# Will this change to a Trainium2 kernel pass its check?

The kernel runs 3 model parts in a row (ast, sdxl, stablelm) on the 8 cores of one Trainium2 chip. It is written with Tile and Bass and kept as a source tree under src/, which a build step joins into one file. The check builds it, runs it in the instruction-level simulator with the race detector on, and compares the outputs with a reference. The source before the change passes.

## The change

~~~diff
--- a/src/sdxl/cross_attention.py
+++ b/src/sdxl/cross_attention.py
@@ -123,7 +123,7 @@
     queries(k, p, lambda: marks.extend([scores(k, p, 0), scores(k, p, 1)]))
     k.stream.window(52)
     k.pe.wait(nc.scalar, k.pe.at)
-    warm = lambda n: k.warm(n, k.arena.banks[1])
+    warm = lambda n, bank=1: k.warm(n, k.arena.banks[bank])
     rows.append(maxima(k, p, 0, marks[1]))
     marks += [scores(k, p, 2), scores(k, p, 3)]
     done.append(probs(k, p, 0, rows[0]))
@@ -135,22 +135,21 @@
     divided = [values(k, p, 0, done[0])]
     rows.append(maxima(k, p, 2, marks[4]))
     warm(1)
-    done.append(probs(k, p, 2, rows[2]))
-    warm(2)
-    divided.append(values(k, p, 1, done[1]))
-    turn(k, p, 0, divided[0])
-    divided.append(values(k, p, 2, done[2]))
     k.loaded("sdxl_b_co", nc.tensor)
     bias, banks = p.wide_of("b_co"), k.arena.banks[0:4]
     cols = [slice(at, at + n) for _, _, at, n in PIECES]
     start = lambda n: seed(k, banks[n], bias[:, cols[n]], (0, p.x[:, cols[n]]))
-    seeds = [start(0)]
-    warm(1)
+    seeds = [start(0), start(1)]
+    done.append(probs(k, p, 2, rows[2]))
+    warm(1, 7)
+    divided.append(values(k, p, 1, done[1]))
+    turn(k, p, 0, divided[0])
+    seeds.append(start(2))
+    divided.append(values(k, p, 2, done[2]))
+    seeds.append(start(3))
+    warm(1, 7)
     turn(k, p, 1, divided[1])
-    seeds += [start(1), start(2)]
-    k.warm(1, k.arena.banks[5])
-    turn(k, p, 2, divided[2])
-    seeds.append(start(3))
     nc.scalar.preload_act_table(ACTF.Gelu_apprx_tanh)
-    project(k, p, "sdxl_co", p.mix_in, PIECES, banks, seeds, [(range(CHUNKS), None)], ready=p.turned)
+    phases, last = [(range(4), None), (range(4, CHUNKS), None)], lambda: turn(k, p, 2, divided[2])
+    project(k, p, "sdxl_co", p.mix_in, PIECES, banks, seeds, phases, meanwhile=last, ready=p.turned)
 
--- a/src/stablelm/heads.py
+++ b/src/stablelm/heads.py
@@ -1,63 +1,71 @@
 from src.common.chip import ARMS, rank_of
 from src.common.dims import ALU, BF16, DIE, HEAD, P
 from src.common.exchange import ENGINES
-from src.stablelm.config import LOCAL, PAIRS, PART, XN_CHUNKS
+from src.stablelm.config import LOCAL, OWN, PAIRS, PART, XN_CHUNKS
 from src.stablelm.weights import NAMES, scaled
 def bias_of(p, name, b):
     n = PAIRS * NAMES.index(name) + b
     return p.bias[:, n : n + 1]
-def project(k, p, name, bank, b):
+def project(k, p, name, bank, b, slots=slice(0, DIE), at=0):
     nc = k.nc
-    bank.claim(nc.tensor)
+    if slots.start == 0 and at == 0:
+        bank.claim(nc.tensor)
     for tally, mark in p.scaled[name]:
         tally.wait(nc.tensor, mark)
-    out = bank.ap[:, :LOCAL].rearrange("p (r n) -> p r n", r=DIE)
+    a, z = (at + OWN * s for s in (slots.start, slots.stop))
+    out = bank.ap[:, a:z].rearrange("p (r n) -> p r n", n=OWN)
     for c in range(XN_CHUNKS):
         w = scaled(k, p, name, c)
-        ins = nc.tensor.matmul(out, lhsT=w[:, b * P : (b + 1) * P], rhs=p.hT_all[:, :, c, :], start=c == 0, stop=c == XN_CHUNKS - 1)
+        ins = nc.tensor.matmul(out, lhsT=w[:, b * P : (b + 1) * P], rhs=p.hT_all[:, slots, c, :], start=c == 0, stop=c == XN_CHUNKS - 1)
     m = k.pe.tick(ins)
-    if b == PAIRS - 1:
+    if b == PAIRS - 1 and slots.stop == DIE:
         for i in range(2):
             k.stream.release(f"lm_{name}{i}", m)
     return m
 def qkv(k, p):
     nc, banks = k.nc, k.arena.banks
     k.dve.wait(nc.vector, p.bias_mark)
-    for tally, mark in (p.h_own, p.got["lm_h"]):
+    for tally, mark in (p.h_own, p.got["lm_pair"]):
         tally.wait(nc.tensor, mark)
-    lag = None
+    places = {"k": banks[3:5], "v": banks[6:8]}
+    own, others = slice(0, DIE // 2), slice(DIE // 2, DIE)
+    def blocks(name, n, slots):
+        for b in range(2 * n, 2 * n + 2):
+            m = project(k, p, name, places[name][n], b, slots, b % 2 * LOCAL)
+        return m
+    for name in "kv":
+        for n in range(2):
+            blocks(name, n, own)
+    tally, mark = p.got["lm_h"]
+    tally.wait(nc.tensor, mark)
+    lags = []
+    for n in range(2):
+        m = blocks("k", n, others)
+        if lags:
+            unite(k, p, *lags.pop(0))
+        lags += [spin(k, p, "k", b, places["k"][n], m, b % 2 * LOCAL) for b in range(2 * n, 2 * n + 2)]
+        bank = places["v"][n]
+        k.pe.wait(nc.scalar, blocks("v", n, others))
+        k.act.tick(nc.scalar.copy(p.vT[:, 2 * n : 2 * n + 2, :].rearrange("p b n -> p (b n)"), bank.ap[:, : 2 * LOCAL]))
+        bank.give(k.act)
+        unite(k, p, *lags.pop(0))
+    v_mark, (lag,) = k.act.at, lags
     for b in range(PAIRS):
-        turned = spin(k, p, "k", b, banks[b % 2])
-        if lag:
-            unite(k, p, *lag)
+        turned = spin(k, p, "q", b, banks[b % 2], project(k, p, "q", banks[b % 2], b))
+        unite(k, p, *lag)
         lag = turned
-    for b in range(PAIRS):
-        bank = banks[4 + b % 2]
-        k.pe.wait(nc.scalar, project(k, p, "v", bank, b))
-        k.act.tick(nc.scalar.copy(p.vT[:, b, :], bank.ap[:, :LOCAL]))
-        bank.give(k.act)
-        if lag:
-            unite(k, p, *lag)
-            lag = None
+        if b == 0:
             far(k, p, "lm_K", p.K[0:HEAD], p.K_far[0:HEAD])
-    v_mark = k.act.at
-    for b in range(PAIRS):
-        turned = spin(k, p, "q", b, banks[b % 2])
-        if b == 0:
             turn_values(k, p, v_mark)
             far(k, p, "lm_V", p.V[:PART], p.V_far[:PART])
-        if lag:
-            unite(k, p, *lag)
-        lag = turned
     p.lag = lag
-def spin(k, p, name, b, bank):
+def spin(k, p, name, b, bank, mark, at=0):
     V, n = k.nc.vector, len(p.united)
-    m = project(k, p, name, bank, b)
-    k.pe.wait(V, m)
+    k.pe.wait(V, mark)
     if n > 1:
         k.pe.wait(V, p.united[n - 2])
     for out, factor in zip(p.turns[n % 2], (p.cos, p.sin)):
-        k.dve.tick(V.scalar_tensor_tensor(out[:], bank.ap[:, :LOCAL], bias_of(p, name, b), factor[:], ALU.add, ALU.mult))
+        k.dve.tick(V.scalar_tensor_tensor(out[:], bank.ap[:, at : at + LOCAL], bias_of(p, name, b), factor[:], ALU.add, ALU.mult))
     bank.give(k.dve)
     p.united.append(0)
     return name, b, n, k.dve.at
@@ -69,10 +77,16 @@
     p.united[n] = k.pe.tick(nc.tensor.matmul(bank.ap[:, :LOCAL], lhsT=p.tables[:, :P], rhs=with_sin[:], start=False, stop=True))
     k.pe.wait(nc.scalar, k.pe.at)
     out = p.K if name == "k" else p.Q
+    for arm in nc.scalar.switch_core_id(n=ARMS):
+        for side in range(2):
+            rows = slice(side * HEAD, (side + 1) * HEAD)
+            dst, src = (t.rearrange("p (a n) -> p a n", a=2) for t in (out[:HEAD, 2 * b + side, :], bank.ap[rows, :LOCAL]))
+            nc.scalar.copy(dst[:, ::-1] if second_pair(arm) else dst, src).then_inc(k.act.sem, 1)
     for side in range(2):
-        rows = slice(side * HEAD, (side + 1) * HEAD)
-        p.turned[name, 2 * b + side] = k.act.tick(nc.scalar.copy(out[:HEAD, 2 * b + side, :], bank.ap[rows, :LOCAL]))
+        p.turned[name, 2 * b + side] = k.act.expect(1)
     bank.give(k.act)
+def second_pair(arm):
+    return rank_of(arm) % DIE >= DIE // 2
 def turn_values(k, p, mark):
     nc, banks = k.nc, k.arena.banks
     k.act.wait(nc.tensor, mark)
@@ -83,8 +97,11 @@
         for b in range(PAIRS):
             ins = nc.tensor.transpose(out[:, b * P : (b + 1) * P], p.vT[:, b, c * PART : (c + 1) * PART], k.ident[:])
         k.pe.wait(eng, k.pe.tick(ins))
-        dst, src = p.V[:PART, c, :, :HEAD], out[:, : PAIRS * P].rearrange("r (h e) -> r h e", e=HEAD)
-        tally.tick(nc.vector.tensor_copy(dst, src) if eng is nc.vector else nc.scalar.copy(dst, src))
+        src = out[:, : PAIRS * P].rearrange("r (h e) -> r h e", e=HEAD)
+        for arm in eng.switch_core_id(n=ARMS):
+            dst = p.V[:PART, 1 - c if second_pair(arm) else c, :, :HEAD]
+            (nc.vector.tensor_copy(dst, src) if eng is nc.vector else nc.scalar.copy(dst, src)).then_inc(tally.sem, 1)
+        tally.expect(1)
         bank.give(tally)
 def far(k, p, name, src, dst):
     pool, ex = k.nc.gpsimd, k.exchange
--- a/src/stablelm/inputs.py
+++ b/src/stablelm/inputs.py
@@ -4,6 +4,8 @@
 from src.common.norm import layer_norm
 from src.stablelm.config import EPS, OWN, OWN_COLS, Y_WIDTH
 BANKS = ((0, 5, False), (5, 10, True))
+def slot(me, rank):
+    return (rank % DIE) ^ (me % DIE & 2)
 def share(k, p, filler):
     nc, ex = k.nc, k.exchange
     odd = slice(1, 96, 2)
@@ -12,13 +14,14 @@
         tally.wait(nc.gpsimd, tally.at)
     flat = lambda t: t.rearrange("p c n -> p (c n)")
     for d in range(1, DIE):
-        ex.send("lm_h", lambda me, to: [(flat(p.hT[:]), flat(p.hT_all[:, me % DIE]))], distances=(d,))
+        ex.send("lm_h" if d > 1 else "lm_pair", lambda me, to: [(flat(p.hT[:]), flat(p.hT_all[:, slot(to, me)]))], distances=(d,))
     k.dve.wait(nc.scalar, k.dve.at)
     k.act.wait(nc.scalar, k.act.at)
     for arm in nc.scalar.switch_core_id(n=ARMS):
-        nc.scalar.copy(flat(p.hT_all[:, rank_of(arm) % DIE]), flat(p.hT[:])).then_inc(k.act.sem, 1)
+        nc.scalar.copy(flat(p.hT_all[:, slot(rank_of(arm), rank_of(arm))]), flat(p.hT[:])).then_inc(k.act.sem, 1)
     p.h_own = k.act, k.act.expect(1)
-    p.got["lm_h"] = ex.got("lm_h")
+    for name in ("lm_pair", "lm_h"):
+        p.got[name] = ex.got(name)
 def residual(k, p):
     nc, ex = k.nc, k.exchange
     pick = k.ident[: 2 * OWN, 1 : 2 * OWN : 2]
--- a/src/stablelm/layer.py
+++ b/src/stablelm/layer.py
@@ -51,7 +51,7 @@
         fold(k, p, "q", c)
     p.scaled["q"] = [(k.dve, k.dve.at), (k.act, k.act.at)]
     add_biases(k, p, bank)
-    k.warm(7, k.arena.banks[3])
+    k.warm(3, k.arena.banks[4])
 def project(k, p):
     k.stream.window(17, k.exchange.left("lm_h"))
     for pt in p.PT:
~~~

## Review

The diff adds a send name lm_pair, reorders hT_all into slots by slot(me, rank), and has unite and turn_values swap the halves back for the second pair when they store Q, K and V. This look asks where hT_all, lm_pair, lm_h, K_far and V_far are placed, sent, awaited and read in src/.

~~~text
$ grep -rnE 'hT_all|lm_pair|"lm_h"|K_far|V_far|lm_K|lm_V|p\.V\b|p\.K\b|p\.vT|p\.lag|p\.hT\b' src
src/sdxl/plan.py:54:        self.hT_all = a.shared("hT_all", [P, 4, CHUNKS, OWN], BF16)
src/common/arena.py:56:    hT_all=(49920, 7680),
src/common/arena.py:67:    lm_K=(5888, 3072),
src/common/arena.py:68:    lm_V=(8960, 2112),
src/common/arena.py:69:    lm_K_far=(11520, 3072),
src/common/arena.py:70:    lm_V_far=(14592, 2112),
src/common/mlp.py:15:    buffer = p.hT_all if buffer is None else buffer
src/common/mlp.py:56:                bank.ap[:, :OWN], lhsT=weights(k, c, names[i], m, j), rhs=p.hT_all[:, 0, j, :], start=n == 0, stop=n == len(p.h_ready) - 1
src/common/mlp.py:84:                            rhs=p.hT_all[:, slots[0] : slots[-1] + 1, j, :],
src/common/attend.py:39:        self.Q, self.K, self.V, self.mixT, self.PT, self.mixn = p.Q, p.K, p.V, p.mixT, p.PT, p.mixn
src/common/qkv.py:41:                send(k, p, "k0", far_plan(slice(0, 1), K=p.K), (k.dve,))
src/common/qkv.py:48:    send(k, p, "k", far_plan(slice(1, units), K=p.K))
src/common/qkv.py:81:        dst = p.K[0:HEAD, 0, u, :] if name == "k" else p.Q[0:HEAD, u * UNIT : (u + 1) * UNIT]
src/common/qkv.py:126:        k.act.tick(nc.scalar.copy(p.V[:, 0, n, 0:units, 0:HEAD], out.rearrange("p (u e) -> p u e", u=units)))
src/common/qkv.py:129:        k.exchange.send("v", far_plan(slice(0, units), V=p.V, chunk=n), distances=(DIE,))
src/ast/layer.py:11:    clear_qk(k, p.Q, p.K, p.V, slice(0, HEADS.units))
src/ast/layer.py:21:        ones_row(k, p.K, slice(0, HEADS.units), cleared)
src/ast/layer.py:25:        clear_qk(k, p.Q, p.K, p.V, rest)
src/ast/layer.py:26:        ones_row(k, p.K, rest, k.dve.at, by_pool=True)
src/ast/plan.py:64:        self.hTq = self.hT_all = a.shared("ast_hT", [P, DIE, CHUNKS, OWN], BF16)
src/stablelm/layer.py:13:    for t in (p.Q, p.K, p.K_far):
src/stablelm/layer.py:15:    for t in (p.K, p.K_far):
src/stablelm/layer.py:18:    pool(lambda: nc.gpsimd.memset(p.V[:], 1.0))
src/stablelm/layer.py:19:    pool(lambda: nc.gpsimd.memset(p.V_far[PART:P], 0.0))
src/stablelm/layer.py:23:            for n, (t, value) in enumerate(((p.K_far[PART : PART + 1], NEVER), (p.K_far[0:HEAD], 0.0), (p.V_far[:PART], 0.0))):
src/stablelm/layer.py:56:    k.stream.window(17, k.exchange.left("lm_h"))
src/stablelm/inputs.py:10:    layer_norm(k, p.y1, EPS, BANKS, None, None, out=p.hT, cols=odd, again=3, filler=filler)
src/stablelm/inputs.py:15:        ex.send("lm_h", lambda me, to: [(flat(p.hT[:]), flat(p.hT_all[:, me % DIE]))], distances=(d,))
src/stablelm/inputs.py:19:        nc.scalar.copy(flat(p.hT_all[:, rank_of(arm) % DIE]), flat(p.hT[:])).then_inc(k.act.sem, 1)
src/stablelm/inputs.py:21:    p.got["lm_h"] = ex.got("lm_h")
src/stablelm/plan.py:36:        self.hT_all = a.shared("lm_hT", [P, DIE, XN_CHUNKS, OWN], BF16)
src/stablelm/plan.py:39:        self.K_far, self.V_far = a.shared("lm_K_far", [P, HEADS, LOCAL], BF16), a.shared("lm_V_far", [P, 2, HEADS, HEAD + 2], BF16)
src/stablelm/plan.py:40:        self.K, self.Q = (a.shared(n, [P, HEADS, LOCAL], BF16) for n in ("lm_K", "lm_Q"))
src/stablelm/plan.py:41:        self.V = a.shared("lm_V", [P, 2, HEADS, HEAD + 2], BF16)
src/stablelm/attention.py:11:    nc.tensor.matmul(bank.ap[:PART, :near], lhsT=q, rhs=p.K[:, h, :near], start=True, stop=False)
src/stablelm/attention.py:13:    tally, mark = p.got["lm_K"]
src/stablelm/attention.py:15:    ins = nc.tensor.matmul(bank.ap[:PART, near : near + LOCAL], lhsT=q, rhs=p.K_far[:, h, :], start=True, stop=True)
src/stablelm/attention.py:37:    nc.tensor.matmul(near.ap[:PART, :LOCAL], lhsT=p.K[:, h, :PART], rhs=q, start=True, stop=False)
src/stablelm/attention.py:40:    nc.tensor.matmul(last, lhsT=p.K[:, h, PART:], rhs=q[:, PART:], start=True, stop=False)
src/stablelm/attention.py:49:        ins = nc.tensor.matmul(far.ap[:PART, c * LOCAL : (c + 1) * LOCAL], lhsT=p.K_far[:, h, c * PART : (c + 1) * PART], rhs=q, start=True, stop=True)
(52 lines in all)
~~~

The grep placed lm_hT at src/stablelm/plan.py line 36 as DIE slots, showed a lm_h window at src/stablelm/layer.py line 56, and listed attention readers of p.K; it did not show how exchanges count. This look follows hT_all into the plan: which tiles and constants are declared there?

~~~text
$ cat -n src/stablelm/plan.py | sed -n '20,99p'
20	            t[m - ROTARY, m] = 1.0
21	        t[e % ROTARY if e < 2 * ROTARY else ROTARY, P + m] = 1.0
22	    return t
23	class Plan:
24	    def __init__(self, k, sdxl):
25	        a = k.arena
26	        self.got, self.y1 = sdxl.got, sdxl.y1
27	        self.cols = self.columns(k)
28	        self.tables = a.kept("lm_tables", [P, 2 * P], BF16)
29	        self.cos, self.sin = a.kept("lm_cos", [P, LOCAL], BF16), a.kept("lm_sin", [P, LOCAL], BF16)
30	        self.masks = a.kept("lm_masks", [P, 2, P], BF16)
31	        self.hT = a.kept("hT", [P, XN_CHUNKS, OWN], BF16, tag="lm_hT_own")
32	        self.shift, self.bias = a.kept("lm_shift", [P, CHUNKS], BF16), a.kept("nmcT", [P, 3 * PAIRS], F32, tag="lm_bias")
33	        self.bias_marks, self.times = {}, {}
34	        self.wv = a.shared("lm_wv", [P, XN_CHUNKS, OWN_COLS], BF16)
35	        self.wk, self.wk_last = a.kept("wide", [P, XN_CHUNKS - 1, OWN_COLS], BF16, tag="lm_wk"), a.kept("onehot", [P, OWN_COLS], BF16, tag="lm_wk9")
36	        self.hT_all = a.shared("lm_hT", [P, DIE, XN_CHUNKS, OWN], BF16)
37	        self.xres = a.shared("lm_xres", [P, 2, OWN_COLS], BF16)
38	        self.mix_all = a.shared("lm_mix_all", [P, DIE, PAIRS, LOCAL], BF16)
39	        self.K_far, self.V_far = a.shared("lm_K_far", [P, HEADS, LOCAL], BF16), a.shared("lm_V_far", [P, 2, HEADS, HEAD + 2], BF16)
40	        self.K, self.Q = (a.shared(n, [P, HEADS, LOCAL], BF16) for n in ("lm_K", "lm_Q"))
41	        self.V = a.shared("lm_V", [P, 2, HEADS, HEAD + 2], BF16)
42	        self.turns = [(a.shared(f"lm_cos{i}", [P, LOCAL], BF16, tag=f"lm_raw_cos{i}"), a.shared(f"lm_sin{i}", [P, LOCAL], BF16, tag=f"lm_raw_sin{i}")) for i in range(2)]
43	        self.vT = a.shared("lm_vT", [P, PAIRS, LOCAL], BF16)
44	        self.mix = a.shared("lm_mix", [P, 2, HEADS, HEAD], BF16)
45	        self.PT = [Slot(a.shared(f"lm_PT{i}", [P, 7 * PART], BF16)[:]) for i in range(2)]
46	        self.mixT = a.shared("lm_mixT", [P, PAIRS, LOCAL], BF16)
47	        self.x_odd = a.shared("lm_x_odd", [OWN, Y_WIDTH], BF16)
48	        self.y = a.shared("lm_y", [P, 2, OWN_COLS], BF16)
49	        self.nmb, self.recs = a.kept("nmb", [P, HEADS, 2], BF16, tag="lm_nmb"), sdxl.maxima[2]
50	        self.rows = [k.nc.dram_tensor(f"y2_{t}", [n, cols], BF16) for t, (_, n, cols) in enumerate(OUT)]
51	        scratch = SHARED + SHARED_PLAN["scratch"][0] + 1024
52	        self.angles = a.put("lm_angles", [P, 2, 3, ROTARY], BF16, scratch)
53	        self.anglesT = a.put("lm_anglesT", [32, 2, POSITIONS], BF16, scratch + 192)
54	    def columns(self, k):
55	        parts = [(key, k.ins[f"stablelm_{key}"][:]) for key in COLUMN_KEYS]
56	        return Columns(k, "lm", KEPT + KEPT_PLAN["cols"][0] + 832, parts, SHARED + SHARED_PLAN["scratch"][0] + 768)
57	    def load_angles(self, k, queue):
58	        for i, key in enumerate(("cos", "sin")):
59	            src = k.ins[f"stablelm_{key}"]
60	            k.side("lm_angles", self.angles[:, i, 0:2, :], src[0 : 2 * P, :].rearrange("(c p) f -> p c f", p=P), queue)
61	            k.side("lm_angles", self.angles[: POSITIONS - 2 * P, i, 2, :], src[2 * P :, :], queue)
62	    def load_table(self, k):
63	        table = k.nc.inline_tensor(tables(), name="lm_table")
64	        k.loads["lm_table"] = Tally(k.tc, "load_lm_table")
65	        k.loads["lm_table"].tick(k.nc.gpsimd.dma_start(out=self.tables[:], in_=table[:]), 16)
66	def constants(k, p, bank_a, bank_b):
67	    nc, pool = k.nc, nc_pool(k)
68	    def columns():
69	        p.cols.turn(bank_b)
70	        first = p.cols.first["b_a"]
71	        p.shift_mark = k.dve.tick(nc.vector.tensor_copy(p.shift[:], p.cols.cols[:, first : first + CHUNKS]))
72	        for t, value in ((p.cos, 0.0), (p.sin, 0.0), (p.anglesT, 1.0)):
73	            k.dve.tick(nc.vector.memset(t[:], value))
74	        k.dve.wait(nc.vector, k.dve.at)
75	        pool(lambda: nc.gpsimd.memset(p.masks[:], 0.0))
76	        for i, sign in ((0, 1), (1, -1)):
77	            pool(
78	                lambda: nc.gpsimd.affine_select(
79	                    out=p.masks[:, i], in_=p.masks[:, i], pattern=[[-sign, P]], compare_op=ALU.is_ge, fill=NEVER, base=0, channel_multiplier=sign
80	                )
81	            )
82	    def turn(i):
83	        k.loaded("lm_angles", nc.tensor)
84	        bank_a.claim(nc.tensor)
85	        out = bank_a.ap.bitcast(BF16)
86	        for c in range(3):
87	            n = min(P, POSITIONS - c * P)
88	            ins = nc.tensor.transpose(out[:ROTARY, c * P : c * P + n], p.angles[:n, i, c, :], k.ident[:n, :n])
89	        k.pe.wait(nc.vector, k.pe.tick(ins))
90	        p.turned_mark = k.dve.tick(nc.vector.tensor_copy(p.anglesT[:ROTARY, i, :], out[:ROTARY, :POSITIONS]))
91	        bank_a.give(k.dve)
92	    def spread(i):
93	        k.loaded("lm_table", nc.tensor)
94	        k.dve.wait(nc.tensor, p.turned_mark)
95	        bank_b.claim(nc.tensor)
96	        ins = nc.tensor.matmul(bank_b.ap[:, :POSITIONS], lhsT=p.tables[:32, P:], rhs=p.anglesT[:, i, :], start=True, stop=True)
97	        k.pe.wait(nc.vector, k.pe.tick(ins))
98	        for arm in nc.vector.switch_core_id(n=ARMS):
99	            first = LOCAL * (rank_of(arm) // DIE)
~~~

The grep showed p.K and K_far read in src/stablelm/attention.py lines 11 to 49. The second pair now projects its keys in swapped halves and swaps them back when storing, and causality needs positions. Which slices, masks and chunk orders do the readers of Q, K and V use?

~~~text
$ cat -n src/stablelm/attention.py | sed -n '1,80p'
1	from src.common.dims import ACTF, ALU, AXIS, BF16, HEAD, SCALE
2	from src.stablelm.config import HEADS, LOCAL, PAIRS, PART
3	from src.stablelm.heads import unite
4	from src.stablelm.output import add_pair, share_mix
5	CHUNKS = ((0, 0), (LOCAL, PART), (288, 0), (480, 0))
6	def score(k, p, h, t):
7	    nc, bank = k.nc, k.arena.banks[(0, 1, 5)[(2 * h + t) % 3]]
8	    k.act.wait(nc.tensor, p.turned["q", h])
9	    bank.claim(nc.tensor)
10	    q, near = p.Q[:, h, t * PART : (t + 1) * PART], (t + 1) * PART
11	    nc.tensor.matmul(bank.ap[:PART, :near], lhsT=q, rhs=p.K[:, h, :near], start=True, stop=False)
12	    nc.tensor.matmul(bank.ap[:PART, near - PART : near], lhsT=k.ident[:, :PART], rhs=p.masks[:, 0, :PART], start=False, stop=True)
13	    tally, mark = p.got["lm_K"]
14	    tally.wait(nc.tensor, mark)
15	    ins = nc.tensor.matmul(bank.ap[:PART, near : near + LOCAL], lhsT=q, rhs=p.K_far[:, h, :], start=True, stop=True)
16	    k.pe.wait(nc.vector, k.pe.tick(ins))
17	    k.dve.tick(nc.vector.tensor_reduce(p.nmb[:PART, h, t : t + 1], bank.ap[:PART, : near + LOCAL], axis=AXIS.X, op=ALU.max, negate=True))
18	    bank.give(k.dve)
19	    p.maxima[h] = k.dve.at
20	def row(k, p, h):
21	    nc = k.nc
22	    bank = k.arena.banks[7]
23	    k.dve.wait(nc.tensor, p.maxima[h])
24	    bank.claim(nc.tensor)
25	    out = bank.ap[HEAD : HEAD + 1]
26	    for t in range(2):
27	        ins = nc.tensor.matmul(out[:, t * PART : (t + 1) * PART], lhsT=p.nmb[:PART, h, t : t + 1], rhs=k.ident[:PART, :PART], start=True, stop=True)
28	    k.pe.wait(nc.scalar, k.pe.tick(ins))
29	    p.rows_done[h] = k.act.tick(nc.scalar.copy(p.Q[HEAD : HEAD + 1, h, :], out[:, :LOCAL]))
30	    bank.give(k.act)
31	def probs(k, p, h):
32	    nc, pt = k.nc, p.PT[h % 2]
33	    k.act.wait(nc.tensor, p.rows_done[h])
34	    q, ident, mask = p.Q[:, h, :], k.ident[:, :PART], p.masks[:, 1, :PART]
35	    near, far = k.arena.banks[2 + h % 2], k.arena.banks[4]
36	    near.claim(nc.tensor)
37	    nc.tensor.matmul(near.ap[:PART, :LOCAL], lhsT=p.K[:, h, :PART], rhs=q, start=True, stop=False)
38	    nc.tensor.matmul(near.ap[:PART, :PART], lhsT=ident, rhs=mask, start=False, stop=True)
39	    last = near.ap[:PART, LOCAL : LOCAL + PART]
40	    nc.tensor.matmul(last, lhsT=p.K[:, h, PART:], rhs=q[:, PART:], start=True, stop=False)
41	    ins = nc.tensor.matmul(last, lhsT=ident, rhs=mask, start=False, stop=True)
42	    k.pe.wait(nc.scalar, k.pe.tick(ins))
43	    pt.claim(nc.scalar)
44	    n = LOCAL + PART
45	    k.act.tick(nc.scalar.activation(pt.ap[:PART, :n], near.ap[:PART, :n], ACTF.Exp, scale=SCALE))
46	    near.give(k.act)
47	    far.claim(nc.tensor)
48	    for c in range(2):
49	        ins = nc.tensor.matmul(far.ap[:PART, c * LOCAL : (c + 1) * LOCAL], lhsT=p.K_far[:, h, c * PART : (c + 1) * PART], rhs=q, start=True, stop=True)
50	    k.pe.wait(nc.scalar, k.pe.tick(ins))
51	    p.probs_done[h] = k.act.tick(nc.scalar.activation(pt.ap[:PART, n : n + 2 * LOCAL], far.ap[:PART, : 2 * LOCAL], ACTF.Exp, scale=SCALE))
52	    far.give(k.act)
53	def values(k, p, h):
54	    nc, width = k.nc, HEAD + 1
55	    k.act.wait(nc.tensor, p.probs_done[h])
56	    bank, pt = k.arena.banks[6], p.PT[h % 2]
57	    bank.claim(nc.tensor)
58	    if h == 0:
59	        tally, mark = p.got["lm_V"]
60	        tally.wait(nc.tensor, mark)
61	    for t in range(2):
62	        out = bank.ap[:PART, (2 * (h % 2) + t) * width : (2 * (h % 2) + t + 1) * width]
63	        chunks = [n for n in range(4) if n != 1 or t == 1]
64	        for n in chunks:
65	            col = CHUNKS[n][0] + t * PART - CHUNKS[n][1]
66	            v = (p.V, p.V_far)[n // 2][:, n % 2, h, :width]
67	            ins = nc.tensor.matmul(out, lhsT=pt.ap[:, col : col + PART], rhs=v, start=n == 0, stop=n == chunks[-1])
68	    m = k.pe.tick(ins)
69	    pt.give(k.pe)
70	    if h % 2 == 0:
71	        return
72	    k.pe.wait(nc.vector, m)
73	    b = h // 2
74	    src = bank.ap[:PART, : 4 * width].rearrange("t (h q e) -> t h q e", h=2, q=2)
75	    rec = p.recs[:PART, b % 2, :].rearrange("t (h q) -> t h q", h=2)
76	    k.dve.wait(nc.vector, k.dve.tick(nc.vector.reciprocal(rec, src[:, :, :, HEAD])))
77	    for side in range(2):
78	        wide = rec[:, side, :].unsqueeze(2).to_broadcast([PART, 2, HEAD])
79	        k.dve.tick(nc.vector.tensor_tensor(p.mix[:PART, :, 2 * b + side, :], src[:, side, :, :HEAD], wide, op=ALU.mult))
80	    bank.give(k.dve)
~~~

The first grep showed ex.send and ex.got by name but not their counting. This look follows the new name lm_pair: where are exchange names, semaphores and their got, left, send and expect functions defined in src/common?

~~~text
$ grep -rnE 'def (send|got|left|expect|tick|wait|claim|give|switch_core_id|rank_of|window|release|warm)|^DIE|^ARMS|^ENGINES|OWN =|LOCAL =|PART =|OWN,|lm_' src/common
src/common/norm.py:1:from src.common.dims import ACTF, ALU, BF16, F32, OWN, P
src/common/norm.py:5:        self.stats = a.kept("stats", [OWN, 8, 6], F32)
src/common/norm.py:6:        self.small = a.kept("small", [OWN, 8], F32)
src/common/norm.py:7:        self.xn = a.kept("xn", [OWN, 1280], BF16)
src/common/norm.py:62:            t = nc.tensor.transpose(dst, b.xn[:, first + c % grouped : first + grouped * P : grouped], k.ident[:OWN, :OWN])
src/common/arena.py:24:    lm_tables=(30656, 512),
src/common/arena.py:25:    lm_cos=(31168, 384),
src/common/arena.py:26:    lm_sin=(31840, 384),
src/common/arena.py:27:    lm_masks=(32512, 512),
src/common/arena.py:29:    lm_shift=(34048, 32),
src/common/arena.py:65:    lm_hT=(0, 3840),
src/common/arena.py:66:    lm_xres=(3840, 2048),
src/common/arena.py:67:    lm_K=(5888, 3072),
src/common/arena.py:68:    lm_V=(8960, 2112),
src/common/arena.py:69:    lm_K_far=(11520, 3072),
src/common/arena.py:70:    lm_V_far=(14592, 2112),
src/common/arena.py:71:    lm_Q=(16704, 3072),
src/common/arena.py:72:    lm_wv=(29440, 10240),
src/common/arena.py:73:    lm_cos0=(39680, 384),
src/common/arena.py:74:    lm_cos1=(40064, 384),
src/common/arena.py:75:    lm_sin0=(40448, 384),
src/common/arena.py:76:    lm_sin1=(40832, 384),
src/common/arena.py:77:    lm_PT0=(42752, 1344),
src/common/arena.py:78:    lm_PT1=(44096, 1344),
src/common/arena.py:79:    lm_mixT=(45440, 1536),
src/common/arena.py:80:    lm_y=(46976, 2048),
src/common/arena.py:81:    lm_mix_all=(49920, 6144),
src/common/arena.py:82:    lm_vT=(60672, 1536),
src/common/arena.py:83:    lm_mix=(62208, 2048),
src/common/arena.py:84:    lm_x_odd=(64256, 2560),
src/common/chip.py:2:ARMS = 128
src/common/chip.py:5:ENGINES = 8
src/common/chip.py:10:def rank_of(arm):
src/common/dims.py:4:DIE = 4
src/common/dims.py:6:OWN = TOKENS // CORES
src/common/core.py:2:from src.common.dims import BF16, OWN, P
src/common/core.py:25:    def warm(self, n, bank, cols=512):
src/common/stream.py:49:    def release(self, name, mark=None):
src/common/stream.py:51:    def window(self, kilobytes, *after):
src/common/mlp.py:1:from src.common.dims import ACTF, ALU, OWN, P
(59 lines in all)
~~~

The plan lines answered placement, and the page ended at line 99 where first is set from LOCAL and rank_of(arm) // DIE. Attention lines 10 to 42 use natural key and query columns. Hazards named so far: spin multiplies slot-ordered columns by p.cos and p.sin, whose column order must match; lm_pair counts; bank sharing in qkv. In what order are p.cos and p.sin filled?

~~~text
$ cat -n src/stablelm/plan.py | sed -n '92,125p'
92	    def spread(i):
93	        k.loaded("lm_table", nc.tensor)
94	        k.dve.wait(nc.tensor, p.turned_mark)
95	        bank_b.claim(nc.tensor)
96	        ins = nc.tensor.matmul(bank_b.ap[:, :POSITIONS], lhsT=p.tables[:32, P:], rhs=p.anglesT[:, i, :], start=True, stop=True)
97	        k.pe.wait(nc.vector, k.pe.tick(ins))
98	        for arm in nc.vector.switch_core_id(n=ARMS):
99	            first = LOCAL * (rank_of(arm) // DIE)
100	            n = min(LOCAL, POSITIONS - first)
101	            nc.vector.tensor_copy((p.cos, p.sin)[i][:, :n], bank_b.ap[:, first : first + n]).then_inc(k.dve.sem, 1)
102	        k.dve.expect(1)
103	        bank_b.give(k.dve)
104	    return [columns, lambda: turn(0), lambda: (spread(0), turn(1)), lambda: spread(1)]
105	def nc_pool(k):
106	    def run(emit):
107	        k.pool.wait(k.nc.gpsimd, k.pool.at)
108	        k.pool.tick(emit())
109	    return run
~~~

The grep of src/common did not show the exchange functions, so their counting is unanswered; heads.py holds the other side of the hazards. This look opens the source under the diff: does spin or unite in the old code touch anything that would undo a permuted column order?

~~~text
$ cat -n src/stablelm/heads.py | sed -n '1,80p'
1	from src.common.chip import ARMS, rank_of
2	from src.common.dims import ALU, BF16, DIE, HEAD, P
3	from src.common.exchange import ENGINES
4	from src.stablelm.config import LOCAL, PAIRS, PART, XN_CHUNKS
5	from src.stablelm.weights import NAMES, scaled
6	def bias_of(p, name, b):
7	    n = PAIRS * NAMES.index(name) + b
8	    return p.bias[:, n : n + 1]
9	def project(k, p, name, bank, b):
10	    nc = k.nc
11	    bank.claim(nc.tensor)
12	    for tally, mark in p.scaled[name]:
13	        tally.wait(nc.tensor, mark)
14	    out = bank.ap[:, :LOCAL].rearrange("p (r n) -> p r n", r=DIE)
15	    for c in range(XN_CHUNKS):
16	        w = scaled(k, p, name, c)
17	        ins = nc.tensor.matmul(out, lhsT=w[:, b * P : (b + 1) * P], rhs=p.hT_all[:, :, c, :], start=c == 0, stop=c == XN_CHUNKS - 1)
18	    m = k.pe.tick(ins)
19	    if b == PAIRS - 1:
20	        for i in range(2):
21	            k.stream.release(f"lm_{name}{i}", m)
22	    return m
23	def qkv(k, p):
24	    nc, banks = k.nc, k.arena.banks
25	    k.dve.wait(nc.vector, p.bias_mark)
26	    for tally, mark in (p.h_own, p.got["lm_h"]):
27	        tally.wait(nc.tensor, mark)
28	    lag = None
29	    for b in range(PAIRS):
30	        turned = spin(k, p, "k", b, banks[b % 2])
31	        if lag:
32	            unite(k, p, *lag)
33	        lag = turned
34	    for b in range(PAIRS):
35	        bank = banks[4 + b % 2]
36	        k.pe.wait(nc.scalar, project(k, p, "v", bank, b))
37	        k.act.tick(nc.scalar.copy(p.vT[:, b, :], bank.ap[:, :LOCAL]))
38	        bank.give(k.act)
39	        if lag:
40	            unite(k, p, *lag)
41	            lag = None
42	            far(k, p, "lm_K", p.K[0:HEAD], p.K_far[0:HEAD])
43	    v_mark = k.act.at
44	    for b in range(PAIRS):
45	        turned = spin(k, p, "q", b, banks[b % 2])
46	        if b == 0:
47	            turn_values(k, p, v_mark)
48	            far(k, p, "lm_V", p.V[:PART], p.V_far[:PART])
49	        if lag:
50	            unite(k, p, *lag)
51	        lag = turned
52	    p.lag = lag
53	def spin(k, p, name, b, bank):
54	    V, n = k.nc.vector, len(p.united)
55	    m = project(k, p, name, bank, b)
56	    k.pe.wait(V, m)
57	    if n > 1:
58	        k.pe.wait(V, p.united[n - 2])
59	    for out, factor in zip(p.turns[n % 2], (p.cos, p.sin)):
60	        k.dve.tick(V.scalar_tensor_tensor(out[:], bank.ap[:, :LOCAL], bias_of(p, name, b), factor[:], ALU.add, ALU.mult))
61	    bank.give(k.dve)
62	    p.united.append(0)
63	    return name, b, n, k.dve.at
64	def unite(k, p, name, b, n, ready):
65	    nc, bank, (with_cos, with_sin) = k.nc, k.arena.banks[2 + n % 2], p.turns[n % 2]
66	    k.dve.wait(nc.tensor, ready)
67	    bank.claim(nc.tensor)
68	    nc.tensor.matmul(bank.ap[:, :LOCAL], lhsT=k.ident[:], rhs=with_cos[:], start=True, stop=False)
69	    p.united[n] = k.pe.tick(nc.tensor.matmul(bank.ap[:, :LOCAL], lhsT=p.tables[:, :P], rhs=with_sin[:], start=False, stop=True))
70	    k.pe.wait(nc.scalar, k.pe.at)
71	    out = p.K if name == "k" else p.Q
72	    for side in range(2):
73	        rows = slice(side * HEAD, (side + 1) * HEAD)
74	        p.turned[name, 2 * b + side] = k.act.tick(nc.scalar.copy(out[:HEAD, 2 * b + side, :], bank.ap[rows, :LOCAL]))
75	    bank.give(k.act)
76	def turn_values(k, p, mark):
77	    nc, banks = k.nc, k.arena.banks
78	    k.act.wait(nc.tensor, mark)
79	    for c, (eng, tally) in enumerate(((nc.vector, k.dve), (nc.scalar, k.act))):
80	        bank = banks[6 + c]
~~~

The diff imports from src/common/exchange.py, and the grep of src/common showed no counting there. This look follows send, got and left: do lm_pair and lm_h get separate semaphores, and does distance 1 reach the partner inside a pair?

~~~text
$ cat -n src/common/exchange.py | sed -n '1,80p'
1	from concourse import bass
2	from src.common.chip import ARMS, ENGINES, FAR, NEAR, place_of, rank_of
3	from src.common.dims import CORES, DIE
4	from src.common.tally import Tally
5	PORTS = 32
6	class Exchange:
7	    def __init__(self, k):
8	        self.k, self.nc = k, k.nc
9	        self.arrivals, self.departures = {}, {}
10	        self.due = {}
11	    def arrived(self, name):
12	        if name not in self.arrivals:
13	            self.arrivals[name] = Tally(self.k.tc, f"arrived_{name}")
14	        return self.arrivals[name]
15	    def sent(self, name):
16	        if name not in self.departures:
17	            self.departures[name] = Tally(self.k.tc, f"sent_{name}")
18	        return self.departures[name]
19	    def left(self, name):
20	        return self.sent(name), self.sent(name).at
21	    def send(self, name, plan, distances=range(CORES), ends=None):
22	        ends = ends or (lambda d: name)
23	        near, far = [d for d in distances if d < DIE], [d for d in distances if d >= DIE]
24	        if far:
25	            groups = ((NEAR, near), (FAR, far))
26	        elif len(near) > 1:
27	            groups = ((NEAR, near[0::2]), (FAR, near[1::2]))
28	        else:
29	            groups = ((NEAR, near), (FAR, near))
30	        for d in distances:
31	            self.arrived(ends(d))
32	            self.due[ends(d)] = self.due.get(ends(d), 0) + ENGINES * sum(d in group for _, group in groups)
33	        counts, idle = set(), []
34	        for arm in self.nc.gpsimd.switch_core_id(n=ARMS):
35	            me = rank_of(arm)
36	            transfers = []
37	            for mask, group in groups:
38	                pieces = []
39	                for d in group:
40	                    moves = plan(me, me ^ d)
41	                    end = dict(write_sem=self.arrived(ends(d)).sem, **place_of(arm, me ^ d))
42	                    moves = [m for src, dst in moves for m in cut(src, dst)]
43	                    if near == [d]:
44	                        moves = split(moves)[groups.index((mask, group))]
45	                    elif mask == FAR:
46	                        moves = moves[len(moves) // 2 :] + moves[: len(moves) // 2]
47	                    pieces += [([src], [bass.Dst(dst, **end)]) for src, dst in moves]
48	                if pieces:
49	                    transfers.append(bass.RemoteDMATransfer(dma_engine_mask=mask, pieces=pieces))
50	            if transfers:
51	                self.nc.gpsimd.remote_dma_fused(transfers, local_sem=self.sent(name).sem)
52	                counts.add(ENGINES * len(transfers))
53	            else:
54	                idle.append(rank_of(arm))
55	        assert len(counts) == 1, (name, counts)
56	        if idle:
57	            for arm in self.nc.gpsimd.switch_core_id(n=ARMS):
58	                if rank_of(arm) in idle:
59	                    self.nc.gpsimd.sem_inc(self.sent(name).sem, max(counts))
60	        self.sent(name).expect(counts.pop())
61	    def got(self, name):
62	        return self.arrived(name), self.arrived(name).expect(self.due.pop(name))
63	    def past(self):
64	        k, n = self.k, self.sent("past").at // ENGINES
65	        k.dve.wait(self.nc.gpsimd, k.idle_mark)
66	        self.send("past", lambda me, to: [(k.idle[:32, 0:1], k.token[:, n : n + 1])], distances=(DIE,))
67	        return self.got("past")
68	    def drain(self, *names):
69	        for name, tally in self.departures.items():
70	            if not names or name in names:
71	                tally.wait(self.nc.gpsimd, tally.at)
72	def split(moves):
73	    pairs = len(moves) // 2 * 2
74	    out = [moves[0:pairs:2], moves[1:pairs:2]]
75	    for src, dst in moves[pairs:]:
76	        half = src.shape[0] // 2
77	        out[0].append((src[:half], dst[:half]))
78	        out[1].append((src[half:], dst[half:]))
79	    return out
80	def cut(src, dst):
~~~

The first grep showed src/stablelm/layer.py lines 13 to 56 clearing K, V and opening a window after lm_h. Hazards from the hunk: weights for v read earlier, warm on bank 4, clears against the new writes. What precedes qkv?

~~~text
$ cat -n src/stablelm/layer.py | sed -n '1,80p'
1	from src.common.chip import ARMS, rank_of
2	from src.common.dims import DIE, HEAD, P
3	from src.stablelm import output
4	from src.stablelm.attention import attention
5	from src.stablelm.config import CHUNKS, NEVER, PART, XN_CHUNKS
6	from src.stablelm.heads import qkv
7	from src.stablelm.inputs import residual, share
8	from src.stablelm.plan import nc_pool
9	from src.stablelm.weights import HALF, add_biases, biases, fold, steps, times
10	def clear(k, p):
11	    nc, pool = k.nc, nc_pool(k)
12	    k.pe.wait(nc.gpsimd, k.pe.at)
13	    for t in (p.Q, p.K, p.K_far):
14	        pool(lambda: nc.gpsimd.memset(t[HEAD:P], 0.0))
15	    for t in (p.K, p.K_far):
16	        pool(lambda: nc.gpsimd.memset(t[HEAD : HEAD + 1], 1.0))
17	    pool(lambda: nc.gpsimd.memset(p.Q[PART : PART + 1], 1.0))
18	    pool(lambda: nc.gpsimd.memset(p.V[:], 1.0))
19	    pool(lambda: nc.gpsimd.memset(p.V_far[PART:P], 0.0))
20	    k.pool.wait(nc.gpsimd, k.pool.at)
21	    for arm in nc.gpsimd.switch_core_id(n=ARMS):
22	        if rank_of(arm) < DIE:
23	            for n, (t, value) in enumerate(((p.K_far[PART : PART + 1], NEVER), (p.K_far[0:HEAD], 0.0), (p.V_far[:PART], 0.0))):
24	                nc.gpsimd.wait_ge(k.pool.sem, k.pool.at + n)
25	                nc.gpsimd.memset(t, value).then_inc(k.pool.sem, 1)
26	        else:
27	            nc.gpsimd.sem_inc(k.pool.sem, 3)
28	    k.pool.expect(3)
29	def in_mlp(k, p):
30	    def done(name):
31	        p.scaled[name] = [(k.dve, k.dve.at)]
32	    p.scaled = {}
33	    v, w = ([*steps(k, p, name), lambda name=name: done(name)] for name in ("v", "k"))
34	    return v[:HALF], v[HALF:] + w
35	def early_biases(k, p):
36	    biases(k, p, "q", k.arena.banks[5])
37	def norm(k, p):
38	    nc, ex = k.nc, k.exchange
39	    p.united, p.turned = [], {}
40	    ex.drain()
41	    nc.gpsimd.sem_inc(k.pool.sem, 1)
42	    drained = k.pool.expect(1)
43	    bank = k.arena.banks[5]
44	    share(k, p, lambda: [biases(k, p, name, bank) for name in ("v", "k")])
45	    for eng in (nc.scalar, nc.vector):
46	        k.pool.wait(eng, drained)
47	    residual(k, p)
48	    for c in range(XN_CHUNKS):
49	        times(k, p, "q", c, on_act=c > 3)
50	    for c in range(CHUNKS - XN_CHUNKS):
51	        fold(k, p, "q", c)
52	    p.scaled["q"] = [(k.dve, k.dve.at), (k.act, k.act.at)]
53	    add_biases(k, p, bank)
54	    k.warm(7, k.arena.banks[3])
55	def project(k, p):
56	    k.stream.window(17, k.exchange.left("lm_h"))
57	    for pt in p.PT:
58	        k.pool.tick(k.nc.gpsimd.memset(pt.ap[PART:P], 0.0))
59	    qkv(k, p)
60	    k.warm(3, k.arena.banks[5])
61	def attend(k, p):
62	    attention(k, p)
63	    output.project(k, p)
~~~

The exchange lines answer that tallies are separate per name, distance 1 is me ^ 1, and each due count has its own got. The heads and layer lines showed no reordering of the angles, while plan.py line 101 copies natural columns. This look checks both open questions: who else writes p.cos or p.sin, and who waits for departures or drains?

~~~text
$ grep -rnE 'p\.cos|p\.sin|\.drain\(|\.left\(|LOCAL =|LOCAL,|PART =|POSITIONS =|ROTARY =|PAIRS =|\.hT\b' src
src/sdxl/cross_attention.py:23:                ins = nc.tensor.matmul(out, lhsT=lhsT, rhs=k.norm.hT[:, c, :], start=(n, j) == (0, 0), stop=n == CHUNKS - 1, skip_group_check=True)
src/schedule.py:62:        k.exchange.drain()
src/common/norm.py:8:        self.hT = a.kept("hT", [P, 10, OWN], BF16)
src/common/norm.py:36:    out = b.hT if out is None else out
src/common/mlp.py:26:        ex.drain(*c.lands_on)
src/common/mlp.py:65:            k.stream.window(c.windows[got], k.exchange.left(got))
src/common/attend.py:16:        ex.drain("k0", "k", "v")
src/common/qkv.py:18:    flat_free = [(k.pe, k.pe.at), ex.left("sum")]
src/common/qkv.py:95:        self.v_left = k.exchange.left("v")
src/ast/layer.py:34:            tally, mark = k.exchange.left("die_b")
src/stablelm/config.py:4:POSITIONS = 320
src/stablelm/config.py:6:LOCAL = 192
src/stablelm/config.py:7:PART = 96
src/stablelm/config.py:10:PAIRS = HEADS // 2
src/stablelm/config.py:11:ROTARY = 8
src/stablelm/layer.py:40:    ex.drain()
src/stablelm/layer.py:56:    k.stream.window(17, k.exchange.left("lm_h"))
src/stablelm/inputs.py:10:    layer_norm(k, p.y1, EPS, BANKS, None, None, out=p.hT, cols=odd, again=3, filler=filler)
src/stablelm/inputs.py:15:        ex.send("lm_h", lambda me, to: [(flat(p.hT[:]), flat(p.hT_all[:, me % DIE]))], distances=(d,))
src/stablelm/inputs.py:19:        nc.scalar.copy(flat(p.hT_all[:, rank_of(arm) % DIE]), flat(p.hT[:])).then_inc(k.act.sem, 1)
src/stablelm/plan.py:8:from src.stablelm.config import CHUNKS, HEADS, LOCAL, NEVER, OUT, OWN, OWN_COLS, PAIRS, PART, POSITIONS, ROTARY, XN_CHUNKS, Y_WIDTH
src/stablelm/plan.py:31:        self.hT = a.kept("hT", [P, XN_CHUNKS, OWN], BF16, tag="lm_hT_own")
src/stablelm/plan.py:72:        for t, value in ((p.cos, 0.0), (p.sin, 0.0), (p.anglesT, 1.0)):
src/stablelm/plan.py:100:            n = min(LOCAL, POSITIONS - first)
src/stablelm/plan.py:101:            nc.vector.tensor_copy((p.cos, p.sin)[i][:, :n], bank_b.ap[:, first : first + n]).then_inc(k.dve.sem, 1)
src/stablelm/attention.py:2:from src.stablelm.config import HEADS, LOCAL, PAIRS, PART
src/stablelm/attention.py:5:CHUNKS = ((0, 0), (LOCAL, PART), (288, 0), (480, 0))
src/stablelm/heads.py:4:from src.stablelm.config import LOCAL, PAIRS, PART, XN_CHUNKS
src/stablelm/heads.py:59:    for out, factor in zip(p.turns[n % 2], (p.cos, p.sin)):
~~~

The layer lines showed a window of 17 kilobytes that waits for lm_h departures, and lm_pair departures now stand outside that wait. This look follows k.stream.window and release: what memory does a window let the stream overwrite?

~~~text
$ cat -n src/common/stream.py | sed -n '1,80p'
1	from src.common.arena import RING
2	from src.common.dims import P
3	from src.common.tally import Tally
4	STEP = 3200
5	AHEAD = 7
6	class Entry:
7	    def __init__(self, name, chunks, *sources):
8	        self.name, self.chunks, self.sources, cols = name, chunks, [], 0
9	        for src in sources:
10	            self.sources.append((cols, src.shape[-1], src))
11	            cols += src.shape[-1]
12	        self.cols = cols
13	        self.bytes = 2 * chunks * cols
14	        self.offset = self.ap = None
15	        self.ahead = []
16	        self.steps = []
17	        self.marks = []
18	        self.freed = None
19	class Side:
20	    def __init__(self, name, emit, size):
21	        self.name, self.emit, self.bytes = name, emit, size
22	class Stream:
23	    def __init__(self, k):
24	        self.k, self.nc, self.eng = k, k.nc, k.nc.sync
25	        self.sems = [Tally(k.tc, f"load{i}") for i in range(2 * AHEAD)]
26	        self.queue, self.resident, self.by_name, self.late = [], [], {}, []
27	        self.head = 0
28	        self.steps = []
29	        self.ahead = 3
30	    def add(self, items):
31	        self.queue += items
32	        for e in items:
33	            assert e.name not in self.by_name, e.name
34	            self.by_name[e.name] = e
35	    def use(self, name, eng=None):
36	        e = self.by_name[name]
37	        while e.ap is None or e.ahead:
38	            self.late.append(self.queue[0].name)
39	            assert self._open(), f"{name}: the ring is too small for this order"
40	            self._next()
41	        for tally, mark in e.marks:
42	            tally.wait(eng or self.nc.tensor, mark)
43	        return e.ap
44	    def use_chunk(self, name, c):
45	        e = self.by_name[name]
46	        end, tally, mark = next(s for s in e.steps if s[0] > c)
47	        tally.wait(self.nc.tensor, mark)
48	        return e.ap[:, c, :]
49	    def release(self, name, mark=None):
50	        self.by_name[name].freed = self.k.pe.at if mark is None else mark
51	    def window(self, kilobytes, *after):
52	        left = 1024 * kilobytes
53	        while self.queue and self._open():
54	            e = self.queue[0]
55	            size = e.bytes if isinstance(e, Side) else e.bytes // e.chunks * (e.ahead[0].stop - e.ahead[0].start)
56	            if size > left:
57	                return
58	            for tally, mark in after:
59	                tally.wait(self.eng, mark)
60	            self._next()
61	            left -= size
62	    def _open(self):
63	        e = self.queue[0]
64	        if isinstance(e, Side) or e.ap is not None:
65	            return True
66	        at = self.head if self.head + e.bytes <= RING else 0
67	        over = [r for r in self.resident if r.offset < at + e.bytes and r.offset + r.bytes > at]
68	        if any(r.freed is None for r in over):
69	            return False
70	        e.over = [r.freed for r in over]
71	        self.resident = [r for r in self.resident if r not in over] + [e]
72	        e.offset = at
73	        flat = self.k.arena.ring[:, at // 2 : at // 2 + e.bytes // 2]
74	        e.ap = flat.rearrange("p (c m) -> p c m", c=e.chunks)
75	        step = min([max(1, STEP // (2 * e.cols)), *(src.group for _, _, src in e.sources if isinstance(src, Grouped))])
76	        e.ahead = [slice(c, min(c + step, e.chunks)) for c in range(0, e.chunks, step)]
77	        self.head = at + e.bytes
78	        return True
79	    def _next(self):
80	        e = self.queue[0]
~~~

The heads lines leave the bank order of qkv undecided: the new project skips claim when at or slots.start is not 0, and spin gives the same bank twice. This look asks how claim and give treat repeated gives.

~~~text
$ grep -rnE 'def |self\.(free|last|users|owner|marks|held)|wait\(|append|release' src/common/tally.py
2:    def __init__(self, tc, name):
6:    def tick(self, ins, by=1):
10:    def expect(self, by):
13:    def wait(self, eng, mark):
18:    def __init__(self, ap):
21:    def claim(self, eng):
23:            tally.wait(eng, mark)
25:    def give(self, tally, mark=None):
26:        self.credits.append((tally, tally.at if mark is None else mark))
~~~

The grep showed p.cos and p.sin used only at plan.py lines 72 and 101 and heads.py line 59, with LOCAL 192 and POSITIONS 320. The stream read showed windows opening over released ring entries; the tally grep showed that gives append credits. This look follows the first hunk: which banks do maxima, probs, values and turn claim?

~~~text
$ cat -n src/sdxl/cross_attention.py | sed -n '42,121p'
42	    for j in range(4):
43	        pair, side = 2 * n + j // 2, j % 2
44	        k.act.wait(nc.tensor, p.keys_mark)
45	        ins = nc.tensor.matmul(bank.ap[:OWN, j * MEM : (j + 1) * MEM], lhsT=p.q2[:, pair, side, :], rhs=p.KTc[:, pair, :], start=True, stop=True)
46	    k.pe.wait(nc.vector, k.pe.tick(ins))
47	    src = bank.ap[:OWN].rearrange("t (j m) -> t j m", j=4)
48	    k.dve.tick(nc.vector.tensor_reduce(p.nmc[:, 4 * n : 4 * n + 4], src, axis=AXIS.X, op=ALU.max, negate=True))
49	    bank.give(k.dve)
50	    return k.dve.at
51	def maxima(k, p, g, mark):
52	    nc, bank = k.nc, k.arena.banks[7]
53	    first, count = GROUPS[g]
54	    k.dve.wait(nc.tensor, mark)
55	    bank.claim(nc.tensor)
56	    out = bank.ap.bitcast(BF16)[:count, : 2 * OWN]
57	    for side in range(2):
58	        src = p.nmc[:, 2 * first + side : 2 * (first + count) : 2]
59	        ins = nc.tensor.transpose(out[:, side * OWN : (side + 1) * OWN], src, k.ident[:OWN, :OWN])
60	    k.pe.wait(nc.scalar, k.pe.tick(ins))
61	    k.act.tick(nc.scalar.copy(p.nmcT[:count, g, :], out))
62	    bank.give(k.act)
63	    return k.act.at
64	def probs(k, p, g, mark):
65	    nc = k.nc
66	    first, count = GROUPS[g]
67	    k.act.wait(nc.tensor, mark)
68	    marks = []
69	    for half in range(count // 2):
70	        bank = k.arena.banks[2 + half]
71	        bank.claim(nc.tensor)
72	        for j in range(2):
73	            pair = first + 2 * half + j
74	            out = bank.ap[:, j * 2 * OWN : (j + 1) * 2 * OWN]
75	            nc.tensor.matmul(out, lhsT=p.KTc[:, pair, :], rhs=p.q2[:, pair].rearrange("p s n -> p (s n)"), start=True, stop=False)
76	            ins = nc.tensor.matmul(out, lhsT=p.onehot[:, pair - first, :], rhs=p.nmcT[:, g, :], start=False, stop=True)
77	        k.pe.wait(nc.scalar, k.pe.tick(ins))
78	        dst = p.PTc[:, 2 * first + 4 * half : 2 * first + 4 * half + 4, :].rearrange("p h n -> p (h n)")
79	        marks.append(k.act.tick(nc.scalar.activation(dst, bank.ap[:, : 4 * OWN], ACTF.Exp, scale=SCALE)))
80	        bank.give(k.act)
81	    return marks
82	def values(k, p, g, marks):
83	    nc = k.nc
84	    first, count = GROUPS[g]
85	    n, heads = count // 2, slice(2 * first, 2 * (first + count))
86	    banks = k.arena.banks[4 : 4 + n]
87	    for half, bank in enumerate(banks):
88	        k.act.wait(nc.tensor, marks[half])
89	        bank.claim(nc.tensor)
90	        for j in range(4):
91	            h = heads.start + 4 * half + j
92	            ins = nc.tensor.matmul(bank.ap[:OWN, j * V_COLS : (j + 1) * V_COLS], lhsT=p.PTc[:, h, :], rhs=p.Vc[:, h, :V_COLS], start=True, stop=True)
93	    k.pe.wait(nc.vector, k.pe.tick(ins))
94	    src = k.arena.psum[:OWN, 4 : 4 + n, : 4 * V_COLS].rearrange("t b (j e) -> t b j e", j=4)
95	    rec = p.rec[:, heads].rearrange("t (b j) -> t b j", b=n)
96	    k.dve.wait(nc.vector, k.dve.tick(nc.vector.reciprocal(rec, src[:, :, :, HEAD])))
97	    wide, dst = rec.unsqueeze(3).to_broadcast([OWN, n, 4, HEAD]), p.mix_tok[:, heads, :].rearrange("t (b j) e -> t b j e", b=n)
98	    k.dve.tick(nc.vector.tensor_tensor(dst, src[:, :, :, :HEAD], wide, op=ALU.mult))
99	    for bank in banks:
100	        bank.give(k.dve)
101	    return k.dve.at
102	def turn(k, p, g, mark):
103	    nc, bank = k.nc, k.arena.banks[6]
104	    first, count = GROUPS[g]
105	    k.dve.wait(nc.tensor, mark)
106	    bank.claim(nc.tensor)
107	    out = bank.ap.bitcast(BF16)
108	    for j in range(count):
109	        src = p.mix_tok[:, 2 * (first + j) : 2 * (first + j) + 2, :].rearrange("t h e -> t (h e)")
110	        ins = nc.tensor.transpose(out[:, j * OWN : (j + 1) * OWN], src, k.ident[:OWN, :OWN])
111	    k.pe.wait(nc.scalar, k.pe.tick(ins))
112	    src = out[:, : count * OWN].rearrange("e (j t) -> e j t", j=count)
113	    k.act.tick(nc.scalar.copy(p.mix_in[:, first : first + count, :], src))
114	    bank.give(k.act)
115	    for c in range(first, first + count):
116	        p.turned[c] = k.act, k.act.at
117	def cross(k, p):
118	    nc = k.nc
119	    k.pool.wait(nc.tensor, k.pool.at)
120	    p.q2_marks, p.turned, marks, rows, done = {}, {}, [], [], []
121	    for name in HEADS.arrivals():
~~~

The last lines show that probs claims banks from 2, maxima 7, values from 4, and turn 6; in the hunk seeds 2 and 3 follow probs 2, so program order conflicts on none of these. Still open are the body of project with meanwhile, send departures and ring order. The angle hazard fires. Does the check report a mismatch of the outputs?

## Verdict

1. The change puts token blocks in hT_all at slot (rank % DIE) ^ (me % DIE & 2). On the second pair the projected columns are therefore swapped in halves of 96; unite and turn_values swap them back when storing K, Q and V.
2. Before, column and position agreed: project read hT_all in rank order, and spin multiplied by p.cos and p.sin in the same order.
3. plan.py lines 99 to 101 still copy the angles from first = LOCAL * (rank // DIE), in natural order, on both pairs. The grep shows no other writer beyond the clear at line 72. spin (heads.py lines 59 and 60) multiplies the still swapped columns, before unite swaps back. So ranks 2 and 3 rotate each token with the angle of one 96 positions away. On ranks 6 and 7 line 100 gives n = 128, so the swapped columns from 128 on meet the zeros of line 72 and the others an angle 96 positions away.
4. This does not cancel: for the own keys of ranks 2 and 3, query and key shift alike within a half, but across the halves their distance changes by 192; on ranks 6 and 7 part of the queries and keys becomes zero. Scores of K near and far then change. This weighs most: wrong values.
5. Exchange: send uses me ^ d, so distance 1 is the pair partner, slots 0 and 1. Tallies and due counts are per name, and both are awaited before their blocks.
6. Banks: k holds 3 and 4, v 6 and 7, q 0 and 1, unite 2 and 3; the gives of bank 3 precede its claim by unite.
7. Cross-attention seeds 2 and 3 follow probs 2. Open: the meanwhile body in project, the lm_pair departure that layer.py line 56 does not await, and ring fit. These are likely harmless.

Forecast: wrong values.

## The check

~~~text
tile_stack_ast_sdxl_stablelm.py: 37 modules, 2774 lines
Relative error of output 0 in the simulator: 3.935e-03
Relative error of output 1 in the simulator: 4.765e-03
Relative error of output 2 in the simulator: 2.843e-02
E   AssertionError: relative error 2.843446e-02 > 2e-2 in output 2
E   assert 0.028434464042525216 < 0.02
1 failed
~~~

## Finding the cause

The result showed a mismatch: output 2 has a relative error of 2.843446e-02 against the limit 2e-2, while outputs 0 and 1 are at 3.935e-03 and 4.765e-03. This patch asks whether placing the angles in slot order brings output 2 below the limit while the early pair projection stays.

The line slot(me, rank) in inputs.py puts the token blocks of the second pair (rank % DIE of 2 and 3) in hT_all with the halves of 96 columns swapped, and project keeps that order in the bank. spin multiplies these columns by p.cos and p.sin, which plan.py lines 99 to 101 fill in natural order from first = LOCAL * (rank // DIE). unite swaps the halves back only after the angles were applied, so queries and keys of ranks 2 and 3 are turned by the angle of a token 96 positions away, and between halves the distance of query and key is wrong by 192. On ranks 6 and 7 the columns from 128 on are multiplied by the zeros of line 72. The scores are wrong in both cases.

~~~diff
--- a/src/stablelm/plan.py
+++ b/src/stablelm/plan.py
@@ -98,8 +98,11 @@
         for arm in nc.vector.switch_core_id(n=ARMS):
             first = LOCAL * (rank_of(arm) // DIE)
             n = min(LOCAL, POSITIONS - first)
-            nc.vector.tensor_copy((p.cos, p.sin)[i][:, :n], bank_b.ap[:, first : first + n]).then_inc(k.dve.sem, 1)
-        k.dve.expect(1)
+            swapped = rank_of(arm) % DIE >= DIE // 2
+            for half, (a, z) in enumerate(((0, PART), (PART, n))):
+                at = PART * (1 - half if swapped else half)
+                nc.vector.tensor_copy((p.cos, p.sin)[i][:, at : at + z - a], bank_b.ap[:, first + a : first + z]).then_inc(k.dve.sem, 1)
+        k.dve.expect(2)
         bank_b.give(k.dve)
     return [columns, lambda: turn(0), lambda: (spread(0), turn(1)), lambda: spread(1)]
 def nc_pool(k):
~~~

The check likely passes, with the error of output 2 below 2e-2, since p.cos and p.sin then follow the slot order of hT_all on both pairs. The two copies per arm are matched by expect(2). Outputs 0 and 1 likely keep their errors.

~~~text
tile_stack_ast_sdxl_stablelm.py: 37 modules, 2777 lines
Relative error of output 0 in the simulator: 3.935e-03
Relative error of output 1 in the simulator: 4.765e-03
Relative error of output 2 in the simulator: 5.059e-03
1 passed
~~~

## Why

On the ranks with rank % DIE of 2 or 3, slot in src/stablelm/inputs.py swaps the two 96-column halves of hT_all. spin in src/stablelm/heads.py multiplies the projected columns in that order by p.cos and p.sin, but spread in src/stablelm/plan.py still filled both in natural order, and unite undoes the swap only afterwards. The changed kernel failed with a relative error of 2.843e-02 in output 2, against a limit of 2e-2. With only spread altered to follow the slots, it passed with 5.059e-03, and outputs 0 and 1 kept their errors. In these runs, output 2 stayed within the limit where p.cos and p.sin stood in the token order of the projected columns that spin multiplies, and exceeded it where the two orders differed.

Read before the verdict: src/stablelm/plan.py:20-99, src/stablelm/attention.py:1-80, src/stablelm/plan.py:92-125, src/stablelm/heads.py:1-80, src/common/exchange.py:1-80, src/stablelm/layer.py:1-80, src/common/stream.py:1-80, src/sdxl/cross_attention.py:42-121.
